# Will this change to a Trainium2 kernel pass its check?

The kernel runs 3 model parts in a row (bertl, mixerl, mpt1b) on the 8 cores of one Trainium2 chip. It is written with Tile and Bass and kept as a source tree under src/, which a build step joins into one file. The check builds it, runs it in the instruction-level simulator with the race detector on, and compares the outputs with a reference. The source before the change passes.

## The change

~~~diff
--- a/src/common/output.py
+++ b/src/common/output.py
@@ -1,10 +1,10 @@
 from src.common.ctx import BF
 ROW = {0: 16, 1: 16, 2: 8}
 def buffers(k):
-    return [k.nc.dram_tensor(f"every{i}", list(o.shape), BF, addr_space="Shared") for i, o in enumerate(k.outs)]
-def gather_rows(link, dst, src, i, hold=False, group=None):
-    return link.gather(dst, src, "R (j q) c -> S (j R q) c", hold=hold, group=group, q=ROW[i])
-def store(k, i, rows, cols=slice(None), act=False):
+    return [k.nc.dram_tensor(f"every{i}", list(o.shape), BF, addr_space="Shared") for i, o in enumerate(k.outs[:2])]
+def gather_rows(link, dst, src, i):
+    return link.gather(dst, src, "R (j q) c -> S (j R q) c", q=ROW[i])
+def store(k, out, src, act=False):
     with k.tc.If((k.pid_both if act else k.pid) == 0):
-        (k.nc.scalar if act else k.nc.sync).dma_start(out=k.outs[i][rows, cols], in_=k.every[i][rows, cols])
+        (k.nc.scalar if act else k.nc.sync).dma_start(out=out, in_=src)
 
--- a/src/mixerl/channelnorm.py
+++ b/src/mixerl/channelnorm.py
@@ -19,10 +19,10 @@
         kept = keep(0, marks[0])
         mean, r, _, m = norms.moments(k, ln, 96, EPS, *marks)
         for n in range(2):
-            m = norms.center(k, s.dve, a["n1"][:, c[n]], pair[:96, n, :], mean, r, m, kept)
+            m = norms.center(k, s.dve, a["n1"][:, c[n]], a["x1m"][:, c[n]], mean, r, m, kept)
         s.ends(full[3], a["ot"], a["y0A"], a["ident"])
-        s.ends(kept, a["x1m"], pair)
-        s.ends(m, ln, a["n1"], pair)
+        s.ends(kept, pair)
+        s.ends(m, ln, a["n1"], a["x1m"])
 def flip(k):
     a = k.a
     parts = [(slice(32 * i, 32 * i + 32), a[f"n1T{i}"][:]) for i in range(3)]
--- a/src/mpt1b/plan.py
+++ b/src/mpt1b/plan.py
@@ -16,6 +16,8 @@
     PLAN[f"prp{_i}"] = (100864 + 1024 * _i, (128, 512), BF, 5, 5)
     PLAN[f"ppart{_i}"] = (109056 + 1024 * _i, (128, 512), BF, 5, 5)
 for _i in range(2):
+    PLAN[f"all_y2a{_i}"] = (10240 + 3072 * _i, (128, 1536), BF, 5, 5)
+    PLAN[f"all_y2b{_i}"] = (16384 + 1024 * _i, (128, 512), BF, 5, 5)
     PLAN[f"y2a{_i}"] = (67584 + 3072 * _i, (16, 1536), BF, 5, 5)
     PLAN[f"y2b{_i}"] = (73728 + 1024 * _i, (16, 512), BF, 5, 5)
 
--- a/src/schedule.py
+++ b/src/schedule.py
@@ -53,7 +53,8 @@
 def rows_out(k, link, i, first, last, src):
     output.gather_rows(link, k.every[i][128 * first : 128 * last, :], src, i)
 def store_tile(k, i, j):
-    output.store(k, i, slice(128 * j, 128 * j + 128))
+    tile = slice(128 * j, 128 * j + 128)
+    output.store(k, k.outs[i][tile, :], k.every[i][tile, :])
 def first_link(k):
     a = k.a
     with Link(k, "attention", 5, [a[n][:] for n in ("recvA", "recvB", "allxA0", "allxA1", "allxA2")]) as link:
@@ -76,12 +77,12 @@
     outs = [a[n][:] for n in ("allxB", *(f"rp{j}" for j in range(6)), "ht", "ot")]
     with Link(k, "tokens", 8, [*outs, k.every[0][0:768, :]]) as link:
         mpt1b_loads.up(k)
-        for c, m in [(0, 0), (0, 1), (0, 2), (0, 3), (1, 0)]:
-            up(k, "wu", f"allxA{c}", f"hidA{c}", m, "bertl")
+        for c, m in [(0, 0), (0, 1), (0, 2), (0, 3), (1, 0), (1, 1), (1, 2)]:
+            up(k, "wu", f"allxA{c}", f"hidA{c}", m, "bertl", drips=(c, m) > (1, 0))
         outproj.project_b(k)
         early = link.group(4)
         for j in range(6):
-            for c, m in {0: [(1, 1)], 1: [(1, 2)], 2: [(1, 3), (2, 0), (2, 1)], 3: [(2, 2), (2, 3)]}.get(j, []):
+            for c, m in {1: [(1, 3)], 2: [(2, 0), (2, 1)], 3: [(2, 2), (2, 3)]}.get(j, []):
                 up(k, "wu", f"allxA{c}", f"hidA{c}", m, "bertl", drips=1)
             if j == 1:
                 outproj.flip_b(k)
@@ -168,8 +169,9 @@
         warm(k, 4, 0)
 def fourth_link(k):
     a = k.a
+    assert len(k.stream.waiting) <= 4
     copies = iter([*((1, j) for j in range(4)), *((0, j) for j in range(6, 10)), (1, 4), (1, 5)])
-    with Link(k, "mpt", 13, [a[f"prp{i}"][:] for i in range(8)] + [k.every[1][512:768, :], k.every[2][:, :]]) as link:
+    with Link(k, "mpt", 13, [a[f"prp{i}"][:] for i in range(8)] + [k.every[1][512:768, :]] + [a[f"all_y2{p}{g}"][:] for p in "ab" for g in range(2)]) as link:
         for m in range(8):
             mlp.up(k, a[f"pwu{m // 4}"], a["palln"], a["phid"], m, None, 0, wm=m % 4)
             k.stream.drip(m < 4)
@@ -190,7 +192,8 @@
     g, n = mpt1b.PIECES[i]
     mpt1b_finish.finish(k, i)
     if n >= 2:
-        rows, cols = slice(128 * g, 128 * g + 128), slice(0, 1536) if n == 2 else slice(1536, 2048)
-        output.gather_rows(link, k.every[2][rows, cols], k.a[f"y2{'a' if n == 2 else 'b'}{g}"][:], 2)
-        output.store(k, 2, rows, cols, act=(g, n) == (0, 3))
+        part, cols = ("a", slice(0, 1536)) if n == 2 else ("b", slice(1536, 2048))
+        gathered = k.a[f"all_y2{part}{g}"][:]
+        output.gather_rows(link, gathered, k.a[f"y2{part}{g}"][:], 2)
+        output.store(k, k.outs[2][128 * g : 128 * g + 128, cols], gathered, act=(g, n) == (0, 3))
 
~~~

## Review

The diff alters fourth_link in src/schedule.py, adds an assertion on k.stream.waiting, moves up calls in the tokens link, and turns an output gather to SBUF tiles. Starting from those hunks: in what order do the links and the drips run around the changed lines?

~~~text
$ cat -n src/schedule.py | sed -n '50,129p'
50	    k.stream.drip(drips)
51	def send_part(k, link, dst, src, group=None):
52	    link.scatter(k.a[dst][:], k.a[src][:], "R (S q) n -> S (R q) n", group=group, S=8)
53	def rows_out(k, link, i, first, last, src):
54	    output.gather_rows(link, k.every[i][128 * first : 128 * last, :], src, i)
55	def store_tile(k, i, j):
56	    output.store(k, i, slice(128 * j, 128 * j + 128))
57	def first_link(k):
58	    a = k.a
59	    with Link(k, "attention", 5, [a[n][:] for n in ("recvA", "recvB", "allxA0", "allxA1", "allxA2")]) as link:
60	        group_a(k)
61	        k.pid = k.nc.sync.partition_id()
62	        k.pid_both = k.nc.partition_id([EngineType.SP, EngineType.Activation])
63	        link.scatter(a["recvA"][:], a["mixA"][:], "R p S t -> S p R t")
64	        warm(k, 3, 3)
65	        outproj.project_a(k)
66	        group_b(k, lambda k: outproj.flip(k, "A"))
67	        for c in range(3):
68	            link.gather(a[f"allxA{c}"][:], a["x1TA"][:, c], "R p k t -> S p R k t")
69	        link.scatter(a["recvB"][:], a["mixB"][:], "R p S t -> S p R t")
70	        k.nc.scalar.preload_act_table_set("gelu_apprx_tanh_and_others")
71	        warm(k, 8, 0)
72	        residual.biases(k)
73	        residual.keep(k, "A")
74	def second_link(k):
75	    a = k.a
76	    outs = [a[n][:] for n in ("allxB", *(f"rp{j}" for j in range(6)), "ht", "ot")]
77	    with Link(k, "tokens", 8, [*outs, k.every[0][0:768, :]]) as link:
78	        mpt1b_loads.up(k)
79	        for c, m in [(0, 0), (0, 1), (0, 2), (0, 3), (1, 0)]:
80	            up(k, "wu", f"allxA{c}", f"hidA{c}", m, "bertl")
81	        outproj.project_b(k)
82	        early = link.group(4)
83	        for j in range(6):
84	            for c, m in {0: [(1, 1)], 1: [(1, 2)], 2: [(1, 3), (2, 0), (2, 1)], 3: [(2, 2), (2, 3)]}.get(j, []):
85	                up(k, "wu", f"allxA{c}", f"hidA{c}", m, "bertl", drips=1)
86	            if j == 1:
87	                outproj.flip_b(k)
88	                link.gather(a["allxB"][:], a["x1TB"][:], "R p k t -> S p R k t")
89	                consts.columns(k, "vecs1", "cols1", 6)
90	                consts.selectors(k)
91	                residual.keep(k, "B")
92	            down(k, "wd", f"hidA{j // 2}", j % 2, f"part{j}", drips=j < 4)
93	            send_part(k, link, f"rp{j}", f"part{j}", early if j < 4 else None)
94	        for m in range(2):
95	            up(k, "wu", "allxB", "hidB", m, "bertl")
96	        secondnorm.add_kept(k, "A")
97	        for tiles in ([0, 1, 2, 3], [4], [5]):
98	            secondnorm.add_up(k, "A", tiles)
99	        secondnorm.second_norm(k, "A")
100	        rows_out(k, link, 0, 0, 3, a["y0A"][0:48])
101	        tokennorm.norm(k)
102	        link.scatter(a["ht"][:], a["h"][:], "R (j q) (S c) -> S (R q) j c", hold=True, S=8, q=16)
103	        rows_out(k, link, 0, 3, 6, a["y0A"][48:96])
104	        for m in range(2, 4):
105	            up(k, "wu", "allxB", "hidB", m, "bertl", drips=2)
106	        warm(k, 4, 0)
107	        for j in (6, 7):
108	            down(k, "wd", "hidB", j - 6, f"part{j}", drips=j == 6)
109	        mpt1b_loads.down(k)
110	        gain.fold(k, "cwu", "cols1", mixerl.COL["g_c0"], mixerl.COL["b_c0"], mixerl.COL["b_c0up"], 0)
111	        warm(k, 5, 0)
112	        tokenmix.up(k)
113	        k.stream.drip()
114	        tokenmix.down(k)
115	        link.scatter(a["ot"][:], a["o2"][:], "R (S q) j c -> S (j q) (R c)", hold=True, S=8, q=16)
116	def third_link(k):
117	    a = k.a
118	    outs = ("alln0", "alln1", "alln2", *(f"mrp{j}" for j in range(6)), *(f"rp{j}" for j in range(6, 10)), "palln")
119	    with Link(k, "channels", 10, [*(a[n][:] for n in outs), k.every[0][768:1280, :], k.every[1][0:512, :]]) as link:
120	        for j in (8, 9):
121	            down(k, "wd", "hidB", j - 6, f"part{j}")
122	        channelnorm.norm(k)
123	        k.stream.drip(2)
124	        warm(k, 10, 0)
125	        channelnorm.flip(k)
126	        for c in range(3):
127	            link.gather(a[f"alln{c}"][:], a[f"n1T{c}"][:], "R p k t -> S p R k t")
128	        channelnorm.keep(k)
129	        warm(k, 14, 0)
~~~

The three earlier links run in the order attention, tokens, channels; in tokens, up(c, m) precedes project_b and ends in k.stream.drip(drips). How do the third and fourth links and their tail order drips, gathers into all_y2 tiles, and stores, per the diff's hunks at the end of src/schedule.py?

~~~text
$ cat -n src/schedule.py | sed -n '130,209p'
130	        behind = link.group(4)
131	        for j in range(6, 10):
132	            send_part(k, link, f"rp{j}", f"part{j}", behind)
133	        early = link.group(3)
134	        folds, copies = iter(range(16)), iter(range(6))
135	        def unit(name, n_folds, drips=0):
136	            if isinstance(name, tuple):
137	                up(k, "cwu", f"alln{name[0]}", f"mhid{name[0]}", name[1], "mixerl", drips)
138	            else:
139	                down(k, "cwd", f"mhid{name // 2}", name % 2, f"mpart{name}", drips)
140	                if name < 4:
141	                    send_part(k, link, f"mrp{name}", f"mpart{name}", early if name < 3 else None)
142	            for j in islice(copies, drips):
143	                store_tile(k, 0, j)
144	            for _ in range(n_folds):
145	                fold.fold(k, next(folds))
146	        for c in range(2):
147	            for m in range(4):
148	                unit((c, m), 1, drips=c)
149	        unit((2, 0), 1, drips=1)
150	        for j in range(4):
151	            unit(j, 1, drips=j < 3)
152	        for m in range(1, 4):
153	            unit((2, m), 1)
154	        unit(4, 0, drips=1)
155	        finish.finish(k, 0, lambda made: norm.norm(k, made))
156	        unit(5, 0)
157	        secondnorm.add_kept(k, "B")
158	        norm.flip(k)
159	        link.gather(a["palln"][:], a["pnT"][:], "R p k t -> S p R k t")
160	        last = link.group(2)
161	        for j in (4, 5):
162	            send_part(k, link, f"mrp{j}", f"mpart{j}", last)
163	        rows_out(k, link, 1, 0, 4, a["y1"][0:64])
164	        mpt1b_finish.odd_rows(k)
165	        secondnorm.add_up(k, "B", [6, 7, 8, 9])
166	        secondnorm.second_norm(k, "B")
167	        rows_out(k, link, 0, 6, 10, a["y0B"][:])
168	        warm(k, 4, 0)
169	def fourth_link(k):
170	    a = k.a
171	    copies = iter([*((1, j) for j in range(4)), *((0, j) for j in range(6, 10)), (1, 4), (1, 5)])
172	    with Link(k, "mpt", 13, [a[f"prp{i}"][:] for i in range(8)] + [k.every[1][512:768, :], k.every[2][:, :]]) as link:
173	        for m in range(8):
174	            mlp.up(k, a[f"pwu{m // 4}"], a["palln"], a["phid"], m, None, 0, wm=m % 4)
175	            k.stream.drip(m < 4)
176	            store_tile(k, *next(copies))
177	            if m == 3:
178	                finish.finish(k, 1)
179	                rows_out(k, link, 1, 4, 6, a["y1"][64:96])
180	        for i, (g, n) in enumerate(mpt1b.PIECES):
181	            if i in (1, 2):
182	                store_tile(k, *next(copies))
183	            mlp.down(k, a[f"pwd{n}"], a["phid"], g, a[f"ppart{i}"])
184	            link.scatter(a[f"prp{i}"][:], a[f"ppart{i}"][:], "R (S x) n -> S (R x) n", S=8)
185	            if i >= mpt1b.LAG:
186	                finish_piece(k, link, i - mpt1b.LAG)
187	        for i in range(len(mpt1b.PIECES) - mpt1b.LAG, len(mpt1b.PIECES)):
188	            finish_piece(k, link, i)
189	def finish_piece(k, link, i):
190	    g, n = mpt1b.PIECES[i]
191	    mpt1b_finish.finish(k, i)
192	    if n >= 2:
193	        rows, cols = slice(128 * g, 128 * g + 128), slice(0, 1536) if n == 2 else slice(1536, 2048)
194	        output.gather_rows(link, k.every[2][rows, cols], k.a[f"y2{'a' if n == 2 else 'b'}{g}"][:], 2)
195	        output.store(k, 2, rows, cols, act=(g, n) == (0, 3))
~~~

The diff asserts that k.stream.waiting has at most four entries on entry to fourth_link, and only drips seem to shrink it. Starting from that name: which lines define the stream, push to it, drip it, or set its waiting list?

~~~text
$ grep -rnE 'waiting|stream\b|drip' src
src/mpt1b/loads.py:2:    k.stream.later(k.ins["mpt1b_w_up"], [(k.a["pwu0"], 0), (k.a["pwu1"], 512)], [0, 1] * 8)
src/mpt1b/loads.py:4:    k.stream.later(k.ins["mpt1b_w_down"], [(k.a[f"pwd{i}"], 512 * i) for i in range(4)], [2, 2, 3, 0, 1, 2, 3, 0, 1, 2, 3, 0, 1, 0, 1, 3])
src/bertl/loads.py:8:    k.stream.load(k.a[vecs], loads, queue)
src/bertl/loads.py:10:    a, ins, load = k.a, k.ins, k.stream.load
src/bertl/loads.py:22:    k.stream.load(k.a["bv"], [(k.a["bv"][0:1, :], k.ins["bertl_b_v"][:].unsqueeze(0))], k.nc.gpsimd)
src/bertl/loads.py:26:    a, ins, stream = k.a, k.ins, k.stream
src/bertl/loads.py:27:    stream.row(a["r_bo"], ins["bertl_b_o"])
src/bertl/loads.py:28:    stream.weight(a["wo"], ins["bertl_w_o"])
src/bertl/loads.py:30:        stream.row(a["r_" + n], ins["bertl_" + src])
src/bertl/loads.py:31:    stream.weight(a["wu"], ins["bertl_w_up"])
src/bertl/loads.py:32:    stream.weight(a["wd"], ins["bertl_w_down"])
src/bertl/loads.py:34:        stream.row(a["r_" + n], ins["bertl_" + src])
src/schedule.py:8:from src.common import consts, gain, mlp, plan, rows, stream
src/schedule.py:27:    k.sems, k.stream = Sems(tc), stream.Stream(k)
src/schedule.py:44:def up(k, w, x, hid, m, layer, drips=0):
src/schedule.py:47:    k.stream.drip(drips)
src/schedule.py:48:def down(k, w, hid, j, part, drips=0):
src/schedule.py:50:    k.stream.drip(drips)
src/schedule.py:85:                up(k, "wu", f"allxA{c}", f"hidA{c}", m, "bertl", drips=1)
src/schedule.py:92:            down(k, "wd", f"hidA{j // 2}", j % 2, f"part{j}", drips=j < 4)
src/schedule.py:105:            up(k, "wu", "allxB", "hidB", m, "bertl", drips=2)
src/schedule.py:108:            down(k, "wd", "hidB", j - 6, f"part{j}", drips=j == 6)
src/schedule.py:113:        k.stream.drip()
src/schedule.py:123:        k.stream.drip(2)
src/schedule.py:135:        def unit(name, n_folds, drips=0):
src/schedule.py:137:                up(k, "cwu", f"alln{name[0]}", f"mhid{name[0]}", name[1], "mixerl", drips)
src/schedule.py:139:                down(k, "cwd", f"mhid{name // 2}", name % 2, f"mpart{name}", drips)
src/schedule.py:142:            for j in islice(copies, drips):
src/schedule.py:148:                unit((c, m), 1, drips=c)
src/schedule.py:149:        unit((2, 0), 1, drips=1)
src/schedule.py:151:            unit(j, 1, drips=j < 3)
src/schedule.py:154:        unit(4, 0, drips=1)
src/schedule.py:175:            k.stream.drip(m < 4)
src/common/ctx.py:11:        self.a = self.sems = self.stream = self.pid = self.pid_both = self.s = None
src/common/stream.py:4:        self.k, self.n, self.ring, self.waiting = k, 0, None, []
src/common/stream.py:47:        self.waiting += [(columns[i][0], *next(pieces[i])) for i in order]
src/common/stream.py:48:    def drip(self, n=1):
src/common/stream.py:50:        for tensor, out, src in self.waiting[:n]:
src/common/stream.py:58:        del self.waiting[:n]
src/common/rows.py:22:        k.stream.indirect([tensor, a["rows_index"]], lambda: nc.gpsimd.indirect_dma_start(
(45 lines in all)
~~~

Drips: src/schedule.py:79-113 gave 7 plus 4 plus 4 plus 1 before line 109, the same after the diff; then 1 at line 113, 2 at 123, 4 at 148, 1 at 149, 3 at 151, 1 at 154. Twelve of sixteen pieces leave four. Starting from src/common/stream.py:47-58: what queue and waits does a drip use?

~~~text
$ cat -n src/common/stream.py | sed -n '1,60p'
1	HEAD, DRIP = 12, 2
2	class Stream:
3	    def __init__(self, k):
4	        self.k, self.n, self.ring, self.waiting = k, 0, None, []
5	        self.rings = {n: [k.tc.alloc_semaphore(f"load{n}_{i}") for i in range(n)] for n in (HEAD, DRIP)}
6	        self.turns = dict.fromkeys(self.rings, 0)
7	        self.soft = k.tc.alloc_semaphore("load_soft")
8	        self.gate_sem, self.gates = k.tc.alloc_semaphore("gate"), 0
9	        self.use(HEAD)
10	    def use(self, ring):
11	        self.ring = ring
12	    def _next(self, ring, n=1):
13	        at = self.turns[ring]
14	        self.turns[ring] += n
15	        return [(at + i) % ring for i in range(n)]
16	    def load(self, tensor, parts, queue=None):
17	        k = self.k
18	        sem = self.soft if queue is k.nc.gpsimd else self.rings[self.ring][self._next(self.ring)[0]]
19	        self.n += 1
20	        with k.tc.tile_critical(name=f"load{self.n}", done={(sem, 16 * len(parts)): [tensor[:]]}):
21	            for out, src in parts:
22	                (queue or k.nc.sync).dma_start(out=out, in_=src).then_inc(sem, 16)
23	    def indirect(self, tensors, start):
24	        self.n += 1
25	        with self.k.tc.tile_critical(name=f"load{self.n}", done={(self.soft, 16): [t[:] for t in tensors]}):
26	            start().then_inc(self.soft, 16)
27	    def _pieces(self, tensor, src, c0):
28	        kt, m = tensor.shape[1], tensor.shape[2]
29	        rows = src[:, c0 : c0 + m].rearrange("(k p) m -> p k m", p=128)
30	        step = max(1, 1024 // m)
31	        return [(tensor[:, i : i + step, :], rows[:, i : i + step, :]) for i in range(0, kt, step)]
32	    def weight(self, tensor, src, c0=0):
33	        k, ring, pieces = self.k, self.rings[self.ring], self._pieces(tensor, src, c0)
34	        counts, done = [0] * len(ring), {}
35	        self.n += 1
36	        with k.tc.tile_critical(name=f"load{self.n}", done=done):
37	            for r, (out, rows) in zip(self._next(self.ring, len(pieces)), pieces):
38	                if counts[r]:
39	                    k.nc.sync.wait_ge(ring[r], counts[r])
40	                k.nc.sync.dma_start(out=out, in_=rows).then_inc(ring[r], 16)
41	                counts[r] += 16
42	            done.update({(ring[r], c): [tensor[:]] for r, c in enumerate(counts) if c})
43	    def row(self, tensor, src):
44	        self.load(tensor, [(tensor[:], src[:].unsqueeze(0).broadcast_to(list(tensor.shape)))])
45	    def later(self, src, columns, order):
46	        pieces = [iter(self._pieces(tensor, src, c0)) for tensor, c0 in columns]
47	        self.waiting += [(columns[i][0], *next(pieces[i])) for i in order]
48	    def drip(self, n=1):
49	        k = self.k
50	        for tensor, out, src in self.waiting[:n]:
51	            sem = self.rings[DRIP][self._next(DRIP)[0]]
52	            self.n += 1
53	            self.gates += 1
54	            with k.tc.tile_critical(name=f"load{self.n}", done={(sem, 16): [tensor[:]]}):
55	                k.nc.tensor.nop().then_inc(self.gate_sem, 1)
56	                k.nc.sync.wait_ge(self.gate_sem, self.gates)
57	                k.nc.sync.dma_start(out=out, in_=src).then_inc(sem, 16)
58	        del self.waiting[:n]
~~~

Open hazards: bytes 10240 to 18432 shared with live tiles; the Link protocol with SBUF outputs in place of a DRAM one; x1m freed later than pair; earlier weight drips overwriting live bytes. Starting from the diff's plan hunk: which tiles does src/mpt1b/plan.py place at which times?

~~~text
$ cat -n src/mpt1b/plan.py | sed -n '1,40p'
1	from src.common.ctx import BF, F32
2	PLAN = {
3	    "odd": (6144, (16, 2, 1024), BF, 4, 5),
4	    "palln": (127488, (128, 8, 8, 32), BF, 4, 5),
5	    "fold0": (137728, (128, 512), F32, 4, 4),
6	    "fold1": (139776, (128, 512), F32, 4, 4),
7	    "phid": (96768, (128, 8, 2, 128), BF, 5, 5),
8	    "pn": (117248, (96, 1024), BF, 5, 5),
9	    "pnT": (119296, (128, 8, 32), BF, 5, 5),
10	}
11	for _i, _at in enumerate((187904, 196096, 51200, 59392)):
12	    PLAN[f"pwd{_i}"] = (_at, (128, 8, 512), BF, 4, 5)
13	for _i in range(2):
14	    PLAN[f"pwu{_i}"] = (150016 + 16384 * _i, (128, 16, 512), BF, 2, 5)
15	for _i in range(8):
16	    PLAN[f"prp{_i}"] = (100864 + 1024 * _i, (128, 512), BF, 5, 5)
17	    PLAN[f"ppart{_i}"] = (109056 + 1024 * _i, (128, 512), BF, 5, 5)
18	for _i in range(2):
19	    PLAN[f"y2a{_i}"] = (67584 + 3072 * _i, (16, 1536), BF, 5, 5)
20	    PLAN[f"y2b{_i}"] = (73728 + 1024 * _i, (16, 512), BF, 5, 5)
~~~

The plan entries carry an offset, shape, type and two numbers. Starting from that format in the diff's plan hunk: which PLAN entries across src/ lie in bytes 10240 to 18432?

~~~text
$ grep -rnE '\([0-9]+( \+ [0-9]+ \* _?[a-z]+)?, \(|PLAN' src
src/mpt1b/plan.py:2:PLAN = {
src/mpt1b/plan.py:3:    "odd": (6144, (16, 2, 1024), BF, 4, 5),
src/mpt1b/plan.py:4:    "palln": (127488, (128, 8, 8, 32), BF, 4, 5),
src/mpt1b/plan.py:5:    "fold0": (137728, (128, 512), F32, 4, 4),
src/mpt1b/plan.py:6:    "fold1": (139776, (128, 512), F32, 4, 4),
src/mpt1b/plan.py:7:    "phid": (96768, (128, 8, 2, 128), BF, 5, 5),
src/mpt1b/plan.py:8:    "pn": (117248, (96, 1024), BF, 5, 5),
src/mpt1b/plan.py:9:    "pnT": (119296, (128, 8, 32), BF, 5, 5),
src/mpt1b/plan.py:12:    PLAN[f"pwd{_i}"] = (_at, (128, 8, 512), BF, 4, 5)
src/mpt1b/plan.py:14:    PLAN[f"pwu{_i}"] = (150016 + 16384 * _i, (128, 16, 512), BF, 2, 5)
src/mpt1b/plan.py:16:    PLAN[f"prp{_i}"] = (100864 + 1024 * _i, (128, 512), BF, 5, 5)
src/mpt1b/plan.py:17:    PLAN[f"ppart{_i}"] = (109056 + 1024 * _i, (128, 512), BF, 5, 5)
src/mpt1b/plan.py:19:    PLAN[f"y2a{_i}"] = (67584 + 3072 * _i, (16, 1536), BF, 5, 5)
src/mpt1b/plan.py:20:    PLAN[f"y2b{_i}"] = (73728 + 1024 * _i, (16, 512), BF, 5, 5)
src/bertl/plan.py:2:PLAN = {
src/bertl/plan.py:3:    "part": (4384, (128, 10, 2, 2), F32, 0, 1),
src/bertl/plan.py:4:    "bv": (4544, (128, 128), BF, 0, 0),
src/bertl/plan.py:5:    "neg": (4800, (128, 10, 2), F32, 0, 0),
src/bertl/plan.py:6:    "wo": (34816, (128, 8, 1024), BF, 0, 2),
src/bertl/plan.py:7:    "hidB": (38912, (128, 4, 4, 128), BF, 3, 3),
src/bertl/plan.py:8:    "wu": (51200, (128, 8, 512), BF, 0, 3),
src/bertl/plan.py:9:    "wd": (59392, (128, 4, 1024), BF, 0, 3),
src/bertl/plan.py:10:    "recvA": (86016, (128, 8, 96), BF, 0, 1),
src/bertl/plan.py:11:    "recvB": (87552, (128, 8, 64), BF, 0, 2),
src/bertl/plan.py:12:    "y0B": (86016, (64, 1024), BF, 4, 5),
src/bertl/plan.py:13:    "allxB": (100864, (128, 8, 8, 64), BF, 0, 3),
src/bertl/plan.py:14:    "xT0": (129536, (128, 8, 640), BF, 0, 0),
src/bertl/plan.py:15:    "xT1": (139776, (128, 8, 640), BF, 0, 0),
src/bertl/plan.py:16:    "s": (133632, (128, 1024), F32, 1, 3),
src/bertl/plan.py:17:    "t": (137728, (128, 1024), F32, 1, 3),
src/bertl/plan.py:18:    "s2": (141824, (128, 1024), F32, 1, 4),
src/bertl/plan.py:19:    "x1TA": (206336, (128, 3, 8, 32), BF, 1, 1),
src/bertl/plan.py:20:    "t2": (145920, (128, 1024), F32, 2, 4),
src/bertl/plan.py:21:    "wq": (150016, (128, 8, 128), BF, 0, 0),
src/bertl/plan.py:22:    "wk": (152064, (128, 8, 128), BF, 0, 0),
src/bertl/plan.py:23:    "wv": (154112, (128, 8, 128), BF, 0, 0),
src/bertl/plan.py:24:    "q0": (156160, (128, 1280), BF, 0, 1),
src/bertl/plan.py:25:    "q1": (158720, (128, 1280), BF, 0, 1),
src/bertl/plan.py:26:    "k0": (161280, (128, 1280), BF, 0, 1),
src/bertl/plan.py:27:    "k1": (163840, (128, 1280), BF, 0, 1),
(100 lines in all)
~~~

Drips use a PE nop on gate_sem, an SP wait and a DMA (src/common/stream.py:54-57). The plan listing ends at src/bertl/plan.py:27, so the tenants of 10240 to 18432 are not closed. Which plan entries outside mpt1b have a four or five digit offset from 0 to 19999?

~~~text
$ grep -rnE '\((0|[1-9][0-9]{2,3}|1[0-9]{4})( \+ [^,]*)?, \(|enumerate\(\(|x1m|"pair|"n1"|"ln"' src
src/mpt1b/plan.py:3:    "odd": (6144, (16, 2, 1024), BF, 4, 5),
src/mpt1b/plan.py:11:for _i, _at in enumerate((187904, 196096, 51200, 59392)):
src/bertl/probs.py:47:    for h, src in enumerate((b0, b1)):
src/bertl/plan.py:3:    "part": (4384, (128, 10, 2, 2), F32, 0, 1),
src/bertl/plan.py:4:    "bv": (4544, (128, 128), BF, 0, 0),
src/bertl/plan.py:5:    "neg": (4800, (128, 10, 2), F32, 0, 0),
src/bertl/plan.py:42:for _i, _n in enumerate(("bo", "ga", "ba", "gm", "bm", "bd")):
src/common/flip.py:13:        for half, line in enumerate((s.act, s.dve)):
src/common/arena.py:30:        self.pairs = [nc.alloc_psum_tensor(f"pair{i}", [128, 2, 512], F32) for i in range(4)]
src/common/plan.py:3:    "ident": (0, (128, 128), BF, 0, 5),
src/common/plan.py:4:    "ones": (256, (128, 128), BF, 0, 5),
src/common/plan.py:5:    "selA": (1024, (128, 6, 96), BF, 0, 5),
src/common/plan.py:6:    "selB": (2176, (128, 4, 64), BF, 0, 5),
src/common/plan.py:7:    "s16": (2688, (128, 16), BF, 0, 5),
src/common/plan.py:8:    "vecs0": (2816, (22, 128), BF, 0, 0),
src/common/plan.py:9:    "vecs1": (3072, (46, 128), BF, 0, 2),
src/common/plan.py:10:    "cols0": (3328, (128, 22), F32, 0, 3),
src/common/plan.py:11:    "cols1": (3424, (128, 46), F32, 0, 5),
src/common/plan.py:13:for _i, (_n, _w) in enumerate((("rows_of", 8), ("rows_tile", 1), ("rows_index", 1))):
src/common/plan.py:14:    PLAN[_n] = (512 + 32 * _i, (128, _w), I32, 0, 0)
src/common/plan.py:15:PLAN["bias"] = (672, (128, 8), BF, 0, 5)
src/common/plan.py:16:PLAN["power"] = (640, (128, 1), F32, 0, 5)
src/common/plan.py:18:    PLAN[f"ln{_i}"] = (3616 + 96 * _i, (128, 24), F32, 0, 5)
src/mixerl/channelnorm.py:16:            return s.act.mark(nc.scalar.copy(out=a["x1m"][:, c[n]], in_=pair[:96, n, :]))
src/mixerl/channelnorm.py:22:            m = norms.center(k, s.dve, a["n1"][:, c[n]], pair[:96, n, :], mean, r, m, kept)
src/mixerl/channelnorm.py:24:        s.ends(kept, a["x1m"], pair)
src/mixerl/channelnorm.py:25:        s.ends(m, ln, a["n1"], pair)
src/mixerl/channelnorm.py:30:        marks = flip_rows(k, a["n1"][:], 96, 3, parts)
src/mixerl/channelnorm.py:35:        s.ends(s.pe.last(), a["n1"], a["ident"])
src/mixerl/channelnorm.py:39:        m = s.dve.mark(k.nc.vector.tensor_tensor(out=a["x1m"][:], in0=a["x1m"][:], in1=a["r_bcd"][:], op=ALU.add))
src/mixerl/channelnorm.py:40:        s.ends(m, a["x1m"], a["r_bcd"])
src/mixerl/plan.py:3:    "wtu": (6144, (128, 6, 512), BF, 0, 3),
src/mixerl/plan.py:4:    "wtd": (12288, (128, 4, 768), BF, 0, 3),
src/mixerl/plan.py:5:    "cwu": (18432, (128, 8, 512), BF, 0, 4),
src/mixerl/plan.py:10:    "ht": (4544, (128, 6, 128), BF, 1, 3),
src/mixerl/plan.py:12:    "x1m": (183808, (96, 1024), F32, 3, 4),
src/mixerl/plan.py:16:    "n1": (196096, (96, 1024), BF, 3, 3),
src/mixerl/plan.py:23:for _j, _at in enumerate((67584, 69632, 71680, 77824, 133632, 135680)):
src/mixerl/finish.py:23:            m = s.dve.mark(nc.vector.tensor_tensor(out=a["y1"][rows, c], in0=a.pairs[pair][rows, n, :], in1=a["x1m"][rows, c], op=ALU.add))
src/mixerl/finish.py:26:        s.ends(m, a["x1m"], a.pairs[pair])
~~~

In src/schedule.py:8 plan is imported from src/common. Starting from that import: which tiles does src/common/plan.py place?

~~~text
$ cat -n src/common/plan.py | sed -n '1,70p'
1	from src.common.ctx import BF, F32, I32
2	PLAN = {
3	    "ident": (0, (128, 128), BF, 0, 5),
4	    "ones": (256, (128, 128), BF, 0, 5),
5	    "selA": (1024, (128, 6, 96), BF, 0, 5),
6	    "selB": (2176, (128, 4, 64), BF, 0, 5),
7	    "s16": (2688, (128, 16), BF, 0, 5),
8	    "vecs0": (2816, (22, 128), BF, 0, 0),
9	    "vecs1": (3072, (46, 128), BF, 0, 2),
10	    "cols0": (3328, (128, 22), F32, 0, 3),
11	    "cols1": (3424, (128, 46), F32, 0, 5),
12	}
13	for _i, (_n, _w) in enumerate((("rows_of", 8), ("rows_tile", 1), ("rows_index", 1))):
14	    PLAN[_n] = (512 + 32 * _i, (128, _w), I32, 0, 0)
15	PLAN["bias"] = (672, (128, 8), BF, 0, 5)
16	PLAN["power"] = (640, (128, 1), F32, 0, 5)
17	for _i in range(8):
18	    PLAN[f"ln{_i}"] = (3616 + 96 * _i, (128, 24), F32, 0, 5)
~~~

The diff changes the outputs handed to Link and moves x1m in channelnorm. Starting from the name Link in src/schedule.py:172: in which file does the class lie, and where are gather, scatter, group and hold defined?

~~~text
$ grep -rnE 'class |def (gather|scatter|group|center|keep|moments|finish|project_b|ends)|buffers\(|gather_rows|store\(' src
src/mpt1b/finish.py:17:def finish(k, i):
src/bertl/outproj.py:53:def project_b(k):
src/bertl/attention.py:47:def group_a(k):
src/bertl/attention.py:70:def group_b(k, flip):
src/bertl/residual.py:18:def keep(k, g):
src/schedule.py:28:    k.every = output.buffers(k)
src/schedule.py:54:    output.gather_rows(link, k.every[i][128 * first : 128 * last, :], src, i)
src/schedule.py:56:    output.store(k, i, slice(128 * j, 128 * j + 128))
src/schedule.py:189:def finish_piece(k, link, i):
src/schedule.py:194:        output.gather_rows(link, k.every[2][rows, cols], k.a[f"y2{'a' if n == 2 else 'b'}{g}"][:], 2)
src/schedule.py:195:        output.store(k, 2, rows, cols, act=(g, n) == (0, 3))
src/common/section.py:1:class Line:
src/common/section.py:17:class Sems:
src/common/section.py:25:class Section:
src/common/section.py:39:    def ends(self, mark, *tensors):
src/common/ctx.py:8:class Ctx:
src/common/output.py:3:def buffers(k):
src/common/output.py:5:def gather_rows(link, dst, src, i, hold=False, group=None):
src/common/output.py:7:def store(k, i, rows, cols=slice(None), act=False):
src/common/arena.py:26:class Arena:
src/common/stream.py:2:class Stream:
src/common/exchange.py:2:class Link:
src/common/exchange.py:13:    def group(self, n):
src/common/exchange.py:24:    def scatter(self, out, in_, pattern, hold=False, group=None, **sizes):
src/common/exchange.py:26:    def gather(self, out, in_, pattern, hold=False, group=None, **sizes):
src/common/exchange.py:28:class Group:
src/common/norms.py:6:def moments(k, ln, rows, eps, *after):
src/common/norms.py:16:def center(k, line, out, src, mean, r, *after):
src/build.py:43:class Module:
src/build.py:112:            self.edit(n.lineno, line.index(n.name.encode(), line.index(b"class " if isinstance(n, ast.ClassDef) else b"def ", n.col_offset) + 4), n.name, self.prefix + n.name)
src/mixerl/channelnorm.py:14:        def keep(n, *after):
src/mixerl/channelnorm.py:36:def keep(k):
src/mixerl/finish.py:15:def finish(k, part, then=None):
~~~

Printed entries show wtu at 6144 and wtd at 12288, both ending in phase 3, while odd ends at 10240 and cwu begins at 18432; no later tenant of 10240 to 18432 was printed. Link is at src/common/exchange.py:2. How does it use its outs, a group and semaphores?

~~~text
$ cat -n src/common/exchange.py | sed -n '1,75p'
1	from src.common import layout
2	class Link:
3	    def __init__(self, k, name, sends, outs):
4	        self.k, self.name, self.n = k, name, 0
5	        self.guard = k.tc.collective(replica_groups=layout.GROUPS, shared_outs=outs, sems=sends)
6	    def __enter__(self):
7	        self.cc = self.guard.__enter__()
8	        self.k.link = self
9	        return self
10	    def __exit__(self, *exc):
11	        assert exc[0] or self.n == len(self.cc.sems), (self.name, self.n)
12	        return self.guard.__exit__(*exc)
13	    def group(self, n):
14	        self.n += 1
15	        return Group(self.cc.sems[self.n - 1], n)
16	    def _send(self, out, in_, hold, group, **word):
17	        group = group or self.group(1)
18	        inc = self.cc.remote_dma_broadcast_einops(out, in_, remote_sem=group.sem, **word)
19	        if group.add(inc, [out]) and hold is not None:
20	            self.cc.wait_inc(group.sem, group.total, acquire=group.outs, block_collective=hold)
21	        return group
22	    def landed(self, group):
23	        self.cc.wait_inc(group.sem, group.total, acquire=group.outs, block_collective=True)
24	    def scatter(self, out, in_, pattern, hold=False, group=None, **sizes):
25	        return self._send(out, in_, hold, group, rearrange=pattern, sizes=sizes or None)
26	    def gather(self, out, in_, pattern, hold=False, group=None, **sizes):
27	        return self._send(out, in_, hold, group, repeat=pattern, sizes=sizes or None)
28	class Group:
29	    def __init__(self, sem, n):
30	        self.sem, self.left, self.total, self.outs = sem, n, 0, []
31	    def add(self, inc, outs):
32	        self.left -= 1
33	        self.total += inc
34	        self.outs += outs
35	        return self.left == 0
~~~

Each gather takes one semaphore unless grouped and its wait_inc acquires its own outs (src/common/exchange.py:13-20); 8 scatters, 1 row gather and 4 final gathers fit 13. Open: pair in src/mixerl/channelnorm.py now ends at kept. Does kept follow the last read of pair, both statistics marks included, and the x1m halves?

~~~text
$ cat -n src/mixerl/channelnorm.py | sed -n '1,42p'
1	from src.common import norms
2	from src.common.ctx import ALU
3	from src.common.flip import flip_rows
4	from src.common.section import Section
5	from src.mixerl.config import EPS
6	def norm(k):
7	    nc, a = k.nc, k.a
8	    ln, pair = a["ln5"], a.pairs[3]
9	    with Section(k, "channel_norm") as s:
10	        c, full = [slice(n * 512, (n + 1) * 512) for n in range(2)], []
11	        for x, last in (("y0A", False), ("ot", True)):
12	            for n in range(2):
13	                full.append(s.pe.mark(nc.tensor.matmul(pair[:96, n, :], lhsT=a["ident"][:96, :96], rhs=a[x][:, c[n]], start=not last, stop=last)))
14	        def keep(n, *after):
15	            s.act.wait(*after)
16	            return s.act.mark(nc.scalar.copy(out=a["x1m"][:, c[n]], in_=pair[:96, n, :]))
17	        marks = [norms.half_stats(k, ln, 0, pair[:96, 0, :], full[2])]
18	        marks.append(norms.half_stats(k, ln, 1, pair[:96, 1, :], keep(1, full[3])))
19	        kept = keep(0, marks[0])
20	        mean, r, _, m = norms.moments(k, ln, 96, EPS, *marks)
21	        for n in range(2):
22	            m = norms.center(k, s.dve, a["n1"][:, c[n]], pair[:96, n, :], mean, r, m, kept)
23	        s.ends(full[3], a["ot"], a["y0A"], a["ident"])
24	        s.ends(kept, a["x1m"], pair)
25	        s.ends(m, ln, a["n1"], pair)
26	def flip(k):
27	    a = k.a
28	    parts = [(slice(32 * i, 32 * i + 32), a[f"n1T{i}"][:]) for i in range(3)]
29	    with Section(k, "flip_c") as s:
30	        marks = flip_rows(k, a["n1"][:], 96, 3, parts)
31	        for i in range(3):
32	            for m in marks[i]:
33	                s.makes(m, a[f"n1T{i}"])
34	                s.ends(m, a.pairs[3])
35	        s.ends(s.pe.last(), a["n1"], a["ident"])
36	def keep(k):
37	    a = k.a
38	    with Section(k, "keep_m") as s:
39	        m = s.dve.mark(k.nc.vector.tensor_tensor(out=a["x1m"][:], in0=a["x1m"][:], in1=a["r_bcd"][:], op=ALU.add))
40	        s.ends(m, a["x1m"], a["r_bcd"])
~~~

kept waits on marks[0] alone, so the DVE read of pair half 1 behind marks[1] may outlast it; flip reads n1 first, which m guards. Open: does warm at src/schedule.py:124 write pairs[3] between norm and flip, and who lies in pwu's bytes 150016 to 182784, which the drips of the diff now claim before project_b?

~~~text
$ grep -rnE 'def warm|pairs\[(3|which|pair|p|i|n|at)\]|dst=|"?: \(1[5-8][0-9]{4}|1[5-8][0-9]{4} \+|in enumerate\(\([^)]*1[5-8][0-9]{4}|nc\.tensor\.matmul\(' src
src/mpt1b/norm.py:18:                mm = nc.tensor.matmul(bank[:, n * 64 : (n + 1) * 64], lhsT=a["pn"][:64, f : f + 128], rhs=a["ident"][:64, :64], start=True, stop=True)
src/mpt1b/plan.py:11:for _i, _at in enumerate((187904, 196096, 51200, 59392)):
src/mpt1b/plan.py:14:    PLAN[f"pwu{_i}"] = (150016 + 16384 * _i, (128, 16, 512), BF, 2, 5)
src/mpt1b/finish.py:12:                full = s.pe.mark(nc.tensor.matmul(bank, lhsT=odd, rhs=a["y1"][:64, c], start=True, stop=True))
src/mpt1b/finish.py:23:        full = s.pe.mark(nc.tensor.matmul(bank, lhsT=a["s16"][:], rhs=a[f"prp{i}"][:], start=True, stop=True))
src/bertl/secondnorm.py:12:                mm = nc.tensor.matmul(a.pairs[SUMS][:rows, n, :], lhsT=a["ident"][:rows, :rows], rhs=part[:, n * 512 : (n + 1) * 512], start=i == 0, stop=False)
src/bertl/secondnorm.py:22:                mm = nc.tensor.matmul(bank, lhsT=a["sel" + g][:, j - tiles[0], :], rhs=rhs, start=False, stop=j == tiles[-1])
src/bertl/inproj.py:14:            mm = nc.tensor.matmul(bank[:, n * 128 : (n + 1) * 128], lhsT=x[:, f::8], rhs=a["ident"][:], start=True, stop=True)
src/bertl/inproj.py:34:        mm = nc.tensor.matmul(bank, lhsT=a[w][:, f, :], rhs=a[f"xT{b}"][:, f, c0 : c0 + n], start=f == 0, stop=f == 7)
src/bertl/inproj.py:59:            nc.tensor.matmul(out, lhsT=lhsT, rhs=a["wv"][:, f, :], start=f == 0, stop=False)
src/bertl/inproj.py:60:        mm = nc.tensor.matmul(out, lhsT=a["ones"][:], rhs=a["bv"][:], start=False, stop=True)
src/bertl/probs.py:20:            mm = nc.tensor.matmul(a.pairs[i][:, h, cols], lhsT=a[f"k{h}"][:, 128 * key : 128 * key + 128], rhs=a[f"q{h}"][:, queries], start=True, stop=True)
src/bertl/probs.py:22:    e = s.act.mark(nc.scalar.activation(out=a[f"p{slot}"][:, :, :w], in_=a.pairs[i][:, :, :w], func=ACT.Exp, scale=0.125))
src/bertl/probs.py:33:            mm = nc.tensor.matmul(a.bank(bank + h)[:, cols], lhsT=lhsT, rhs=a[f"p{slot}"][:, h, cols], start=first, stop=last)
src/bertl/plan.py:21:    "wq": (150016, (128, 8, 128), BF, 0, 0),
src/bertl/plan.py:22:    "wk": (152064, (128, 8, 128), BF, 0, 0),
src/bertl/plan.py:23:    "wv": (154112, (128, 8, 128), BF, 0, 0),
src/bertl/plan.py:24:    "q0": (156160, (128, 1280), BF, 0, 1),
src/bertl/plan.py:25:    "q1": (158720, (128, 1280), BF, 0, 1),
src/bertl/plan.py:26:    "k0": (161280, (128, 1280), BF, 0, 1),
src/bertl/plan.py:27:    "k1": (163840, (128, 1280), BF, 0, 1),
src/bertl/plan.py:28:    "v": (168960, (128, 10, 256), BF, 0, 1),
src/bertl/plan.py:29:    "nm": (174080, (128, 10, 128), BF, 0, 1),
src/bertl/plan.py:30:    "mixA": (176640, (128, 8, 96), BF, 0, 1),
src/bertl/plan.py:31:    "mixB": (178176, (128, 8, 64), BF, 0, 1),
src/bertl/plan.py:32:    "xbA": (183808, (96, 1024), F32, 0, 1),
src/bertl/plan.py:33:    "xbB": (187904, (64, 1024), F32, 0, 2),
src/bertl/outproj.py:12:        bank = a.pairs[pair][:rows, n, :]
src/bertl/outproj.py:14:            mm = nc.tensor.matmul(bank, lhsT=a["recv" + g][:, r, :], rhs=a["wo"][:, r, n * 512 : (n + 1) * 512], start=r == 0, stop=r == 7)
src/bertl/outproj.py:26:        m = s.dve.mark(nc.vector.tensor_tensor(out=a[sn][:rows, c], in0=a.pairs[pair][:rows, n, :], in1=a["xb" + g][:, c], op=ALU.add))
src/bertl/outproj.py:43:        s.ends(m, a.pairs[pair])
src/bertl/attention.py:11:    s.dve.wait(s.pe.mark(nc.tensor.matmul(out, lhsT=a["vecs0"][:], rhs=a["ident"][:22, :22], start=True, stop=True)))
src/bertl/attention.py:20:        k.nc.tensor.matmul(a.bank(bank).rearrange("p (a b) -> p a b", a=4), lhsT=a["ones"][:], rhs=rhs, start=True, stop=True)
src/bertl/scores.py:18:                mm = nc.tensor.matmul(out, lhsT=lhsT, rhs=rhs, start=True, stop=True)
src/bertl/scores.py:38:        mm = nc.tensor.matmul(a.bank(i)[:, t * 128 : (t + 1) * 128], lhsT=a["nm"][:, 5 * b + i0 + t, :], rhs=a["ident"][:], start=True, stop=True)
src/common/flip.py:3:    banks, full = [a.pairs[pair][:, half, : 4 * rows] for half in range(2)], []
src/common/flip.py:8:            mm = nc.tensor.matmul(banks[half][:, n * rows : (n + 1) * rows], lhsT=src[:, f * 128 : (f + 1) * 128], rhs=a["ident"][:rows, :rows], start=True, stop=True)
src/common/warm.py:2:def warm(k, n, pair):
src/common/warm.py:6:        out = a.pairs[pair][:, 0, :].rearrange("p (a b) -> p a b", a=4)
src/common/warm.py:8:            mm = nc.tensor.matmul(out, lhsT=a["ones"][:], rhs=rhs, start=True, stop=True)
(62 lines in all)
~~~

warm(k, 10, 0) selects pairs[0] by src/common/warm.py:2-6, so it leaves pairs[3] alone. How does the check come out when the partition layout of the final gather and the release of mixB have stayed open?

## Verdict

1. The change gathers the last output into SBUF, claims two weight drips before project_b, and centers from x1m instead of PSUM.
2. Bytes: wtu and wtd hold 6144 to 18432 and end in phase 3 (src/mixerl/plan.py:3-4). odd ends at 10240 and cwu begins at 18432, so phase 5 likely has the range free. The code that enforces phases was not read.
3. Semaphores: 8 scatters, 1 row gather and 4 final gathers still fill 13. Each wait acquires its own outs (src/common/exchange.py:18-20), now the tile that the store reads.
4. PSUM: pair ends at kept, which follows marks[0] but not the DVE read behind marks[1] (src/mixerl/channelnorm.py:17-19). This weighs most. warm(k, 10, 0) uses pair 0. flip needs n1, made by DVE after both marks, so its PE write is likely ordered after that read.
5. x1m: kept follows both ACT copies, center waits on it, and m now ends x1m.
6. Drips: 12 of 16 pieces are issued before the fourth link, as before, so the assertion holds with 4. Former tenants of the pwu bytes end in phase 0 or 1. The earlier DMA into pwu1, which shares bytes with mixB, has to follow the send of mixB in the closed attention link; its release code was not read and stays open, likely harmless.
7. Open: whether the library takes the split partition target (j R q) in SBUF. The ot scatter already targets (j q) in SBUF, so it is likely accepted.

Forecast: passes.

## The check

~~~text
tile_stack_bertl_mixerl_mpt1b.py: 41 modules, 1416 lines
Relative error of output 0 in the simulator: 3.098e-03
Relative error of output 1 in the simulator: 4.505e-03
Relative error of output 2 in the simulator: 5.262e-03
1 passed
~~~

## What the pass rests on

The check passed with output errors up to 5.262e-03, so the partition layout of the gather and the release of mixB did no harm in this run. The x1m read of half 0 at src/mixerl/channelnorm.py:22 rests on kept. Which engine reads x1m in norms.center, and do moments or half_stats wait on ACT by any other way?

~~~text
$ cat -n src/common/norms.py | sed -n '1,45p'
1	from src.common.ctx import ALU
2	def half_stats(k, ln, h, src, *after):
3	    s = k.s
4	    s.dve.wait(*after)
5	    return s.dve.mark(k.nc.vector.bn_stats(out=ln[: src.shape[0], 6 * h : 6 * h + 6], in_=src))
6	def moments(k, ln, rows, eps, *after):
7	    s = k.s
8	    mean, var, v, r = (ln[:rows, i : i + 1] for i in (12, 13, 14, 16))
9	    s.dve.wait(*after)
10	    m = s.dve.mark(k.nc.vector.bn_aggr(out=ln[:rows, 12:14], in_=ln[:rows, 0:12].rearrange("p (c s) -> p c s", s=6)))
11	    s.pool.wait(m)
12	    s.pool.wait(s.pool.mark(k.nc.gpsimd.tensor_scalar(out=v, in0=var, scalar1=eps, scalar2=None, op0=ALU.add)))
13	    p = s.pool.mark(k.nc.gpsimd.tensor_tensor(out=r, in0=v, in1=k.a["power"][:rows], op=ALU.pow))
14	    s.ends(p, k.a["power"])
15	    return mean, r, m, p
16	def center(k, line, out, src, mean, r, *after):
17	    line.wait(*after)
18	    return line.mark(line.eng.tensor_scalar(out=out, in0=src, scalar1=mean, scalar2=r, op0=ALU.subtract, op1=ALU.mult))
19	def affine(k, line, out, t, src, mean, r, gain, bias, m=None, p=None):
20	    line.wait(m)
21	    m = line.mark(line.eng.scalar_tensor_tensor(out=t, in0=src, scalar=mean, in1=gain, op0=ALU.subtract, op1=ALU.mult))
22	    line.wait(m, p)
23	    return line.mark(line.eng.scalar_tensor_tensor(out=out, in0=t, scalar=r, in1=bias, op0=ALU.mult, op1=ALU.add))
~~~

Waits are given as marks on Line objects from src/common/section.py:1. How does Line.wait turn a mark into a semaphore wait, and does ends add any wait between engines in the same section?

~~~text
$ cat -n src/common/section.py | sed -n '1,60p'
1	class Line:
2	    def __init__(self, section, eng, sem):
3	        self.section, self.eng, self.sem, self.n, self.seen = section, eng, sem, 0, {}
4	    def mark(self, inst):
5	        inst.then_inc(self.sem, 1)
6	        self.n += 1
7	        return self, self.n
8	    def wait(self, *marks):
9	        for m in marks:
10	            if isinstance(m, list):
11	                self.wait(*m)
12	            elif m is not None and m[0].section is self.section and self.seen.get(m[0], 0) < m[1]:
13	                self.eng.wait_ge(m[0].sem, m[1])
14	                self.seen[m[0]] = m[1]
15	    def last(self):
16	        return (self, self.n) if self.n else None
17	class Sems:
18	    def __init__(self, tc):
19	        names = ("pe", "act", "dve", "pool")
20	        self.sets = [{n: tc.alloc_semaphore(f"{n}_{i}") for n in names} for i in range(3)]
21	        self.turn = 0
22	    def take(self):
23	        self.turn += 1
24	        return self.sets[self.turn % len(self.sets)]
25	class Section:
26	    def __init__(self, k, name):
27	        self.k, self.name = k, name
28	    def __enter__(self):
29	        nc, sems = self.k.nc, self.k.sems.take()
30	        self.pe = Line(self, nc.tensor, sems["pe"])
31	        self.act = Line(self, nc.scalar, sems["act"])
32	        self.dve = Line(self, nc.vector, sems["dve"])
33	        self.pool = Line(self, nc.gpsimd, sems["pool"])
34	        self.done, self.sole, self.rest = {}, set(), []
35	        self.k.s = self
36	        self.guard = self.k.tc.tile_critical(name=self.name, done=self.done)
37	        self.guard.__enter__()
38	        return self
39	    def ends(self, mark, *tensors):
40	        if mark[0].section is self:
41	            self.rest.append((mark, tensors))
42	    def makes(self, mark, *tensors):
43	        self.sole.add((mark[0], mark[1]))
44	        self._list(mark, tensors)
45	    def _list(self, mark, tensors):
46	        self.done.setdefault((mark[0].sem, mark[1]), []).extend(t[:] for t in tensors)
47	    def __exit__(self, *exc):
48	        if exc[0] is None:
49	            for (line, n), tensors in self.rest:
50	                if (line, n) in self.sole:
51	                    if (line, line.n) in self.sole:
52	                        line.wait(line.last())
53	                        line.mark(line.eng.nop())
54	                    n = line.n
55	                self._list((line, n), tensors)
56	            for line in (self.pe, self.act, self.dve, self.pool):
57	                if line.n:
58	                    self.done.setdefault((line.sem, line.n), [])
59	        return self.guard.__exit__(*exc)
~~~

center on the DVE line waits only for its marks, and moments returns the pool mark (src/common/norms.py:11-18). DVE met ACT count 1 before half_stats 1, through keep(1), while kept is ACT count 2. Does dropping kept from the center call expose the x1m read of half 0?

In src/mixerl/channelnorm.py:22 the changed center call reads a["x1m"], which ACT writes by keep(0) with mark kept. The kept argument makes DVE wait for ACT count 2. The other chain covers half 1 only: half_stats waits for keep(1), ACT count 1. Neither moments nor its pool mark waits for keep(0). Without kept, the DVE read of x1m columns 0 to 511 has no order after the ACT write of the same columns, so the race detector should report a data race between these two accesses.

~~~diff
--- a/src/mixerl/channelnorm.py
+++ b/src/mixerl/channelnorm.py
@@ -19,7 +19,7 @@
         kept = keep(0, marks[0])
         mean, r, _, m = norms.moments(k, ln, 96, EPS, *marks)
         for n in range(2):
-            m = norms.center(k, s.dve, a["n1"][:, c[n]], a["x1m"][:, c[n]], mean, r, m, kept)
+            m = norms.center(k, s.dve, a["n1"][:, c[n]], a["x1m"][:, c[n]], mean, r, m)
         s.ends(full[3], a["ot"], a["y0A"], a["ident"])
         s.ends(kept, pair)
         s.ends(m, ln, a["n1"], a["x1m"])
~~~

Data race: the detector should raise RaceCondition on tile x1m, between the ACT copy of half 0 and the DVE tensor_scalar in center that reads the same half within channel_norm.

~~~text
tile_stack_bertl_mixerl_mpt1b.py: 41 modules, 1416 lines
E   concourse.bass_interp.WorkerRaceCondition: Worker process crashed during simulation: 2 (exit code 1), 3 (exit code 1), 4 (exit code 1), 5 (exit code 1), 6 (exit code 1), 7 (exit code 1), 8 (exit code 1)
E   Worker 2 raised bass_rust.RaceCondition: Single-core race (core 1)
E   READ(timed_kernel/x1m_2151) without proper synchronization with prior op WRITE(timed_kernel/x1m_2151) which is Activation instruction #109, but this READ is only synchronized with Activation instructions through #108.
E   Prior Instruction I-2156 : ACT TensorCopy wait:S[dve_0]>=32 out=[dt.float32@timed_kernel/x1m_2151_set:[[1024, 96], [1, 512]]] in=[dt.float32@pair3_set:[[1024, 96], [1, 512]]]  update:S[act_0]++1 layer=timed_kernel
E   Current Instruction I-2166 : DVE TensorScalarPtr wait:S[pool_0]>=9 out=[dt.bfloat16@timed_kernel/n1_2164_set:[[1024, 96], [1, 512]]] in=[dt.float32@timed_kernel/x1m_2151_set:[[1024, 96], [1, 512]], dt.float32@timed_kernel/ln5_2141_set+12:[[24, 96], [1, 1]], dt.float32@timed_kernel/ln5_2141_set+16:[[24, 96], [1, 1]]] op0=AluOpType.subtract reverse0=False op1=AluOpType.mult reverse1=False apply_transpose=False is_tensor_scalar_addr=False is_scalar_tensor_tensor=False is_tensor_tensor_scan=False negate_second_output=False  update:S[dve_0]++1 layer=timed_kernel
E   Prior WRITE AP: PhysicalAccessPattern(ap=[[1024, 96], [1, 512]], offset=0, dtype=dt.float32, dynamic_ap_info=None, memref='timed_kernel/x1m_2151', memsetref='timed_kernel/x1m_2151_set', shape_register=None, bass_ap=None)
E   Current READ AP: PhysicalAccessPattern(ap=[[1024, 96], [1, 512]], offset=0, dtype=dt.float32, dynamic_ap_info=None, memref='timed_kernel/x1m_2151', memsetref='timed_kernel/x1m_2151_set', shape_register=None, bass_ap=None)
E   Shadow view of prior WRITE:642
E   Shadow view of current READ:642
E   Prior Instruction Traceback:
E     File "test_sim_stack_bertl_mixerl_mpt1b.py", line 1161, in test_tile_stack_bertl_mixerl_mpt1b
E       _rtest()
E     File "test_sim_stack_bertl_mixerl_mpt1b.py", line 867, in test_tile_stack_bertl_mixerl_mpt1b
E       _ret = tile_stack_bertl_mixerl_mpt1b_kernel(tc, ins, outs)
E     File "src/main.py:6, in tile_stack_bertl_mixerl_mpt1b_kernel
E       schedule__run(tc, ins, outs)
E     File "src/schedule.py:42, in schedule__run
E       schedule__third_link(k)
E     File "src/schedule.py:123, in schedule__third_link
E       mixerl_channelnorm__norm(k)
E     File "src/mixerl/channelnorm.py:19, in mixerl_channelnorm__norm
E       kept = keep(0, marks[0])
E     File "src/mixerl/channelnorm.py:16, in keep
E       return s.act.mark(nc.scalar.copy(out=a["x1m"][:, c[n]], in_=pair[:96, n, :]))
E   Current Instruction Traceback:
E     File "test_sim_stack_bertl_mixerl_mpt1b.py", line 1161, in test_tile_stack_bertl_mixerl_mpt1b
E       _rtest()
E     File "test_sim_stack_bertl_mixerl_mpt1b.py", line 867, in test_tile_stack_bertl_mixerl_mpt1b
E       _ret = tile_stack_bertl_mixerl_mpt1b_kernel(tc, ins, outs)
E     File "src/main.py:6, in tile_stack_bertl_mixerl_mpt1b_kernel
E       schedule__run(tc, ins, outs)
E     File "src/schedule.py:42, in schedule__run
E       schedule__third_link(k)
E     File "src/schedule.py:123, in schedule__third_link
E       mixerl_channelnorm__norm(k)
E     File "src/mixerl/channelnorm.py:22, in mixerl_channelnorm__norm
E       m = common_norms__center(k, s.dve, a["n1"][:, c[n]], a["x1m"][:, c[n]], mean, r, m)
E     File "src/common/norms.py:18, in common_norms__center
E       return line.mark(line.eng.tensor_scalar(out=out, in0=src, scalar1=mean, scalar2=r, op0=common_ctx__ALU.subtract, op1=common_ctx__ALU.mult))
E   caused by RuntimeError: in instruction I-2166: OpDebugInfo(OpDebugInfoData { op_name: None, tensorizer_id: None, filename: Some("tile_stack_bertl_mixerl_mpt1b.py"), lineno: Some(254), bass_funcname: Some("common_norms__center"), kernel_name: Some("test_tile_stack_bertl_mixerl_mpt1b:timed_kernel"), 
E   (The other workers' errors are in this exception's `raised`, and on stderr.)
1 failed
~~~

## Why

In the changed src/mixerl/channelnorm.py, center on DVE reads x1m, which ACT fills from pair. Passing kept to center makes DVE wait for ACT's second mark in the section, the copy of half 0; half_stats for half 1 had waited only for the first, keep(1). The changed kernel passed. With only kept taken out of that call, worker 2 raised RaceCondition between the ACT TensorCopy writing x1m and the DVE read in center. The runs isolate this wait alone, not the earlier release of pair, the earlier drips, or the gathers into the all_y2 tiles. In these runs, where ACT copied the halves of x1m in turn, a DVE wait for the first copy's mark did not cover the second: reading that half failed without the second mark and held with it.

Read before the verdict: src/schedule.py:50-129, src/schedule.py:130-209, src/common/stream.py:1-60, src/mpt1b/plan.py:1-40, src/common/plan.py:1-70, src/common/exchange.py:1-75, src/mixerl/channelnorm.py:1-42.
